# Will this change to a Trainium2 kernel pass its check?

The kernel runs 3 model parts in a row (qformer, siglip, santa) on the 8 cores of one Trainium2 chip. It is written with Tile and Bass and kept as a source tree under src/, which a build step joins into one file. The check builds it, runs it in the instruction-level simulator with the race detector on, and compares the outputs with a reference. The source before the change passes.

## The change

~~~diff
--- a/src/common/arena.py
+++ b/src/common/arena.py
@@ -14,6 +14,7 @@
     "wire": 33792,
     "out": 4096,
 }
+BANKS = ((0, 1), (2,), (3,), (4, 5), (6, 7))
 class Arena:
     def __init__(self, nc, slab):
         self.nc, self.base, self.at = nc, slab, {}
@@ -22,7 +23,10 @@
             self.at[name] = (offset, size)
             offset += size
         self.size = offset
-        self.banks = [nc.alloc_psum_tensor(f"bank{i}", [128, 512], F32) for i in range(8)]
+        self.banks = {}
+        for group in BANKS:
+            name = "bank" + "".join(map(str, group))
+            self.banks |= dict.fromkeys(group, nc.alloc_psum_tensor(name, [128, 512 * len(group)], F32))
     @staticmethod
     def total():
         return sum(ZONES.values())
@@ -43,7 +47,11 @@
             at += (need + 31) // 32 * 32
         return placed
     def f32(self, bank):
+        first = next(group[0] for group in BANKS if bank in group)
+        return self.banks[bank][:, (bank - first) * 512 : (bank - first + 1) * 512]
+    def bf16(self, bank):
+        return self.f32(bank).bitcast(BF16)
+    def wide(self, bank):
+        assert any(len(group) == 2 and group[0] == bank for group in BANKS)
         return self.banks[bank][:, :]
-    def bf16(self, bank):
-        return self.banks[bank][:, :].bitcast(BF16)
 
--- a/src/common/kit.py
+++ b/src/common/kit.py
@@ -13,7 +13,7 @@
         self.lines = Lines(tc)
         self.arena = Arena(nc, slab)
         self.place, self.line_up = self.arena.place, self.arena.line_up
-        self.f32, self.bf16 = self.arena.f32, self.arena.bf16
+        self.f32, self.bf16, self.wide = self.arena.f32, self.arena.bf16, self.arena.wide
         self.fixed = set()
         self.half = {}
     def read_half(self, engine):
--- a/src/qformer/cross.py
+++ b/src/qformer/cross.py
@@ -1,54 +1,41 @@
 from src.common.matmul import add_col, chain, copy, flips
-from src.common.softmax import inverse, share
+from src.common.softmax import expo, inverse, peak, share
 from src.qformer import config as c
 from src.qformer.selfattn import mix_head
 A, B, LOW = slice(0, 128), slice(128, 192), slice(0, 64)
-def queries(s, plan, bank, normed):
+COL = 3
+def queries(s, plan, bank):
     out = s.kit.f32(bank)
-    s.wait("pe", *normed)
     for at, cols in ((out[:, 0:128], A), (out[LOW, 128:256], B)):
         done = chain(s, at, [(plan.w_cq[:, t, cols], plan.x1T[:, t, :]) for t in range(c.TILES)])
     a = add_col(s, "dve", plan.cq_a[:, :], out[:, 0:128], plan.cols_a[:, 14:15], [done], scale=c.SCALE)
-    return a, add_col(s, "dve", plan.cq_b[:, :], out[LOW, 128:256], plan.cols_a[LOW, 15:16], scale=c.SCALE)
+    return a, add_col(s, "dve", plan.cq_b[:, :], out[LOW, 128:256], plan.cols_a[LOW, 15:16], scale=c.SCALE), done
 def head(plan, h):
     if h < 2:
         at = slice(h * 64, (h + 1) * 64)
         return plan.cq_a[at, :], plan.ck_a[at, :, :]
     return plan.cq_b[:, :], plan.ck_b[:, :, :]
-def scores(s, plan, banks, heads, after):
-    marks = []
-    for h in heads:
-        q, k = head(plan, h)
-        for i in range(2):
-            out = s.kit.f32(banks[2 * h + i])
-            marks.append(s.op("pe", after, s.kit.pe.matmul, out, q, k[:, i, :], start=True, stop=True))
-    return marks
-def peaks(s, plan, h, banks, scored):
-    kit, nb, at = s.kit, plan.soft.nb, 4 * h
-    col = lambda i: nb[:, at + i : at + i + 1]
+def scores(s, plan, h, bank, after):
+    q, k = head(plan, h)
+    s.wait("pe", *after)
     for i in range(2):
-        half = kit.f32(banks[2 * h + i])
-        top = s.op("dve", [scored[i]], kit.dve.tensor_reduce, col(i), half, kit.X, kit.ALU.max, negate=True)
-    return s.op("dve", [top], kit.dve.tensor_tensor, col(2), col(0), col(1), kit.ALU.min)
-def exponentials(s, plan, h, banks, top):
-    kit, soft, at, marks = s.kit, plan.soft, 4 * h, []
-    for i in range(2):
-        p, half, col = plan.cp[:, h, i * 512 : (i + 1) * 512], kit.f32(banks[2 * h + i]), slice(at + i, at + i + 1)
-        how = {"bias": soft.nb[:, at + 2 : at + 3], "scale": 1.0, "accum_out": soft.sm[:, col]}
-        marks.append(s.op("act", top, kit.act.activation, p, half, kit.ACT.Exp, **how))
-    return marks
-def spread(s, plan, h, exps):
-    kit, sm, at = s.kit, plan.soft.sm, 4 * h
-    col = lambda i: sm[:, at + i : at + i + 1]
-    total = s.op("dve", exps, kit.dve.tensor_tensor, col(2), col(0), col(1), kit.ALU.add)
-    done = inverse(s, plan.soft, slice(at + 2, at + 3), [total])
-    return share(s, "dve", plan.soft, at + 2, plan.cp[:, h, :], [done])
-def turn(s, plan, h, bank, shared, after=()):
-    spots = s.kit.bf16(bank)
-    cut = lambda t: slice(t * 128, (t + 1) * 128)
-    flipped = flips(s, [(spots[:, cut(t)], plan.cp[:, h, cut(t)]) for t in range(8)], [shared, *after])
-    rows = plan.cpT[:, h * 8 : (h + 1) * 8, :].rearrange("p k n -> p (k n)")
-    return lambda engine: copy(s, engine, rows, spots, [flipped])
-def mix(s, plan, banks, h, turned):
-    return mix_head(s, banks, plan.cv, plan.cpT, 8, h, [turned])
+        mark = s.op("pe", (), s.kit.pe.matmul, s.kit.f32(bank + i), q, k[:, i, :], start=True, stop=True)
+    return mark
+def soften(s, plan, h, bank, scored):
+    wide, col = s.kit.wide(bank), COL + h
+    top = peak(s, plan.soft, slice(col, col + 1), wide, [scored])
+    return expo(s, plan.soft, col, plan.cp[h][:, :], wide, [top])
+def spread(s, plan, h, exp):
+    col = COL + h
+    done = inverse(s, plan.soft, slice(col, col + 1), [exp])
+    return share(s, "dve", plan.soft, col, plan.cp[h][:, :], [done])
+def turn(s, plan, h, banks, shared):
+    rows, n, moved = plan.cpT[h][:, :, :].rearrange("p k n -> p (k n)"), 8 // len(banks), []
+    for i, bank in enumerate(banks):
+        spots, cut = s.kit.bf16(bank), lambda t: slice(t * 128, (t + 1) * 128)
+        flipped = flips(s, [(spots[:, cut(t)], plan.cp[h][:, cut(n * i + t)]) for t in range(n)], [shared])
+        moved.append((rows[:, n * i * 128 : n * (i + 1) * 128], spots[:, : n * 128], [flipped]))
+    return lambda *engines: [copy(s, engine, *move) for engine, move in zip(engines, moved)]
+def mix(s, plan, banks, h):
+    return mix_head(s, banks, plan.cv, [plan.cpT[h][:, t, :] for t in range(8)], h, ())
 
--- a/src/qformer/layer.py
+++ b/src/qformer/layer.py
@@ -48,22 +48,25 @@
         s.keep([started], plan.x, plan.b_o, kit.consts.eye, kit.consts.ones)
         s.rest(plan.mem, plan.memT, plan.w_ck, plan.w_o, kit.consts.zeros)
     stream.batch("w_cq", gate)
-THIRD = range(0, 7), range(7, 10), range(10, 11)
+THIRD = range(0, 7), range(7, 11)
 THIRD_BANK = 7
 def first_close(kit, plan, wires, stream):
+    stream.batch("vec2", kit.lines.opened + 1)
     with section(kit, "first_close") as s:
         picked = close.pick(s, plan, plan.all1)
+        s.gate(picked[0])
         projected = close.project(s, plan, FIRST, plan.mixT, plan.w_o, picked)
         paired, keys = [source.pair_weights(s, plan, half, w, "act") for half, w in enumerate((plan.w_ck, plan.w_cv))], []
         def fill():
             keys.append(source.keep_keys(s, plan, KEYS_BANK, source.keys(s, plan, KEYS_BANK, KEYS[1])))
             source.third_head(s, plan, THIRD_BANK, THIRD[0], paired)
         normed = close.norm(s, plan, FIRST, (0, 3), projected, plan.x1T, plan.cols_a, fill)
-        gate = s.gate(*keys)
-        third = source.third_head(s, plan, THIRD_BANK, THIRD[1])
+        third = source.keep_third(s, plan, THIRD_BANK, source.third_head(s, plan, THIRD_BANK, THIRD[1]))
         s.keep(keys, plan.ck_a)
+        s.keep(third[:1], plan.ck_b)
+        s.keep(third[1:], plan.v_2)
         s.banks(keys, KEYS_BANK)
-        s.banks([third], THIRD_BANK)
+        s.banks(third[1:], THIRD_BANK)
         s.keep([normed[2], normed[5]], plan.x1T)
         s.banks([normed[2]], 0)
         s.banks([normed[5]], 3)
@@ -71,68 +74,54 @@
         s.keep(picked, plan.all1)
         s.rest(plan.mixT, plan.xn, plan.w_o, plan.w_ck, plan.w_cv, plan.w_2, plan.memT)
         s.rest(plan.cols_a, *plan.stats.tensors, kit.consts.eye, kit.consts.power)
-    stream.batch("w_co", gate)
-    wires.swap("keys a", source.swap(plan, "keys a"))
-SCORES = (4, 5, 6, 7, 0, 1)
-CROSS_MIX = (5, 6)
+    for name in ("keys a", "keys b"):
+        wires.swap(name, source.swap(plan, name))
+SCORES = (4, 0, 6)
+VALUES = (2, 3)
+ASKED, BACK = 6, 7
 def cross_start(kit, plan, wires, stream):
     with section(kit, "cross_start") as s:
-        asked = cross.queries(s, plan, 2, ())
-        keys, values = source.keep_third(s, plan, THIRD_BANK, source.third_head(s, plan, THIRD_BANK, THIRD[2]))
-        gate = s.gate(keys)
-        scored = cross.scores(s, plan, SCORES, (0,), [asked[1]])
-        scored += cross.scores(s, plan, SCORES, (1,), [values])
-        third = source.turn_back(s, plan, 3, ())
-        evacs = [source.values(s, plan, 0, 0, "act"), source.values(s, plan, 2, 1, "dve")]
-        tops = [cross.peaks(s, plan, h, SCORES, scored[2 * h : 2 * h + 2]) for h in range(2)]
-        exps = cross.exponentials(s, plan, 0, SCORES, tops[:1])
-        out = [evac() for evac in evacs]
-        s.keep([keys], plan.ck_b)
-        s.keep([*out, third], plan.cv)
-        s.banks(out[:1], 0)
-        s.banks(out[1:], 1)
-        s.banks([asked[1]], 2)
-        s.banks([third], 3)
-        s.banks(exps[1:], 4, 5)
-        s.banks(tops[1:], 6, 7)
-        s.keep([asked[1]], plan.cq_a, plan.cq_b)
-        s.keep(exps, plan.cp, plan.soft.sm)
-        s.keep([exps[1], tops[1]], plan.soft.nb)
-        s.rest(plan.x1T, plan.w_cq, plan.cols_a, plan.ck_a, plan.v_2, plan.w_cv, plan.w_2, plan.memT, kit.consts.eye)
-    wires.swap("keys b", source.swap(plan, "keys b"))
-    stream.batch("vec2", gate)
+        *asked, done = cross.queries(s, plan, ASKED)
+        gate = s.gate(done)
+        back = source.turn_back(s, plan, BACK, ())
+        source.value(s, plan, 0, VALUES[0])
+        scored = [cross.scores(s, plan, 0, SCORES[0], asked), cross.scores(s, plan, 1, SCORES[1], ())]
+        first = source.value(s, plan, 1, VALUES[0])
+        scored.append(cross.scores(s, plan, 2, SCORES[2], [back]))
+        source.value(s, plan, 2, VALUES[1])
+        second = source.value(s, plan, 3, VALUES[1])
+        exps = [cross.soften(s, plan, 0, SCORES[0], scored[0])]
+        out = [source.keep_values(s, plan, 0, VALUES[0], "act", first)]
+        exps.append(cross.soften(s, plan, 1, SCORES[1], scored[1]))
+        out.append(source.keep_values(s, plan, 2, VALUES[1], "act", second))
+        turned = [cross.turn(s, plan, 0, (4,), cross.spread(s, plan, 0, exps[0]))]
+        exps.append(cross.soften(s, plan, 2, SCORES[2], scored[2]))
+        turned.append(cross.turn(s, plan, 1, (5,), cross.spread(s, plan, 1, exps[1])))
+        turned = [turned[0]("dve"), turned[1]("act")]
+        turned.append(cross.turn(s, plan, 2, (0, 1), cross.spread(s, plan, 2, exps[2]))("dve", "act"))
+        s.keep([back, *out], plan.cv)
+        s.banks(out[:1], VALUES[0])
+        s.banks(out[1:], VALUES[1])
+        s.banks([*turned[0], *turned[1]], 4, 5)
+        s.banks(turned[2], 0, 1)
+        s.banks(exps[2:], 6, 7)
+        for h in range(3):
+            s.keep(turned[h], plan.cpT[h])
+        s.keep(scored[1:2], plan.cq_a, plan.ck_a)
+        s.keep(scored[2:], plan.cq_b, plan.ck_b)
+        s.rest(*plan.cp, *plan.soft.tensors, kit.consts.eye)
+        s.rest(plan.x1T, plan.w_cq, plan.cols_a, plan.v_2, plan.w_cv, plan.memT)
+    stream.batch("w_up", gate)
     wires.swap("values", source.swap(plan, "values"))
-def cross_attention(kit, plan, wires, stream):
+def cross_attention(kit, plan, wires):
     with section(kit, "cross_attention") as s:
-        scored = cross.scores(s, plan, SCORES, (2,), ())
-        gate = s.gate(scored[1])
-        exps = [cross.exponentials(s, plan, 1, SCORES, ())]
-        first = cross.turn(s, plan, 0, 2, cross.spread(s, plan, 0, ()))
-        warm(s, 2, 4)
-        tops = cross.peaks(s, plan, 2, SCORES, scored)
-        turned = [first("act")]
-        exps.append(cross.exponentials(s, plan, 2, SCORES, [tops]))
-        second = cross.turn(s, plan, 1, 3, cross.spread(s, plan, 1, exps[0]))
-        turned.append(second("dve"))
-        warm(s, 3, 4)
-        marks = [cross.mix(s, plan, CROSS_MIX, h, turned[h]) for h in range(2)]
-        third = cross.turn(s, plan, 2, 4, cross.spread(s, plan, 2, exps[1]))
-        warm(s, 1, 7)
-        turned.append(third("dve"))
-        marks.append(cross.mix(s, plan, CROSS_MIX, 2, turned[2]))
-        mixed = selfattn.finish_mix(s, CROSS_MIX, marks, plan.cols_a[:, 16:18], plan.mix2)
+        marks = [cross.mix(s, plan, VALUES, h) for h in range(3)]
+        mixed = selfattn.finish_mix(s, VALUES, marks, plan.cols_a[:, 16:18], plan.mix2)
         s.keep(mixed, plan.mix2)
-        s.banks([mixed[0]], 5)
-        s.banks([mixed[1]], 6)
-        s.banks([exps[1][1], marks[2]], 0, 1, 7)
-        s.banks([turned[0]], 2)
-        s.banks([turned[1]], 3)
-        s.banks([turned[2]], 4)
-        s.keep([scored[1]], plan.cq_b, plan.ck_b)
-        s.keep([marks[2]], plan.cv, plan.cpT)
-        s.rest(plan.cp, plan.cols_a)
-        s.rest(*plan.soft.tensors, kit.consts.eye)
-    stream.batch("w_down", gate)
+        s.banks([mixed[0]], VALUES[0])
+        s.banks([mixed[1]], VALUES[1])
+        s.keep([marks[2]], plan.cv, *plan.cpT)
+        s.rest(plan.cols_a)
     wires.post("mix2", [gather(plan.all2[:, :, :], plan.mix2[:, :], ROWS)])
 def feed_forward(kit, plan, wires, stream, pack):
     consts, rows, sums, banks = kit.consts, (0, 1), (4, 7), (5, 6, 0, 1, 2, 3)
--- a/src/qformer/plan.py
+++ b/src/qformer/plan.py
@@ -26,8 +26,9 @@
             },
         ).items():
             setattr(self, name, tensor)
-        wide = {"cp": bf(128, c.HEADS, c.SOURCE), "cpT": bf(128, c.HEADS * 8, c.HALF)}
-        self.cp, self.cpT = lay("act", wide, at=3 * c.DIM * 2).values()
+        wide = {f"cp{h}": bf(128, c.SOURCE) for h in range(c.HEADS)} | {f"cpT{h}": bf(128, 8, c.HALF) for h in range(c.HEADS)}
+        wide = list(lay("act", wide, at=3 * c.DIM * 2).values())
+        self.cp, self.cpT = wide[: c.HEADS], wide[c.HEADS :]
         self.mem = kit.place("mem", "a0", 0, [128, 4, c.SOURCE_DIM])
         after = {"memT": bf(128, c.SOURCE_TILES, c.OWN), "w_2": bf(128, c.SOURCE_TILES, 128), "v_2": bf(128, c.OWN)}
         self.memT, self.w_2, self.v_2 = lay("a1", after).values()
--- a/src/qformer/selfattn.py
+++ b/src/qformer/selfattn.py
@@ -66,16 +66,17 @@
         if h:
             turned[h - 1] = copy(s, *turned[h - 1])
     turned[2] = copy(s, *turned[2])
-    marks = [mix_head(s, MIX, plan.v, plan.pT, 2, h, [turned[h], *v_marks]) for h in range(3)]
+    tiles = [[plan.pT[:, 2 * h + t, :] for t in range(2)] for h in range(3)]
+    marks = [mix_head(s, MIX, plan.v, tiles[h], h, [turned[h], *v_marks]) for h in range(3)]
     return marks, turned, finish_mix(s, MIX, marks, plan.cols_self[:, 4:6], plan.mix1)
 MIX = (6, 1)
-def mix_head(s, banks, v, p_turned, tiles, h, after):
+def mix_head(s, banks, v, tiles, h, after):
     low, high = slice(0, 64), slice(64, 128)
     first, second = s.kit.f32(banks[0]), s.kit.f32(banks[1])
     whole = [(first[(low, high)[h], 0:128], slice(0, 128))] if h < 2 else [(second[low, 0:64], low), (second[high, 0:64], high)]
     s.wait("pe", *after)
     for spot, positions in whole:
-        done = chain(s, spot, [(v[:, t, h * 64 : (h + 1) * 64], p_turned[:, tiles * h + t, positions]) for t in range(tiles)])
+        done = chain(s, spot, [(v[:, t, h * 64 : (h + 1) * 64], p[:, positions]) for t, p in enumerate(tiles)])
     return done
 def finish_mix(s, banks, marks, bias, out):
     first, second = s.kit.f32(banks[0])[:, 0:128], s.kit.f32(banks[1])[:, 0:64]
--- a/src/qformer/source.py
+++ b/src/qformer/source.py
@@ -29,13 +29,12 @@
     spots = s.kit.bf16(bank)[:, 0:256].rearrange("p (m n) -> p m n", m=4)
     flipped = flips(s, [(spots[:, m, :], plan.v_2[HIGH, m * 128 : (m + 1) * 128]) for m in range(4)], after, base=64)
     return copy(s, "act", plan.cv[:, 0:4, 128:192], spots, [flipped])
-def values(s, plan, m, bank, engine):
-    out = s.kit.f32(bank)
-    for i in range(2):
-        at = slice((m + i) * 128, (m + i + 1) * 128)
-        done = chain(s, out[:, i * 128 : (i + 1) * 128], [(plan.memT[:, t, at], plan.w_cv[:, t, 0:128]) for t in range(K)])
-    spots = out[:, 0:256].rearrange("p (i n) -> p i n", i=2)
-    return lambda: copy(s, engine, plan.cv[:, m : m + 2, 0:128], spots, [done])
+def value(s, plan, m, bank):
+    out, at = s.kit.f32(bank)[:, m % 2 * 128 : m % 2 * 128 + 128], slice(m * 128, (m + 1) * 128)
+    return chain(s, out, [(plan.memT[:, t, at], plan.w_cv[:, t, 0:128]) for t in range(K)])
+def keep_values(s, plan, m, bank, engine, done):
+    spots = s.kit.f32(bank)[:, 0:256].rearrange("p (i n) -> p i n", i=2)
+    return copy(s, engine, plan.cv[:, m : m + 2, 0:128], spots, [done])
 def swap(plan, name):
     if name == "values":
         return [(plan.cv[:, 4:8, :], plan.cv[:, 0:4, :])]
--- a/src/schedule.py
+++ b/src/schedule.py
@@ -33,7 +33,7 @@
         three = SantaPlan(kit, two.end)
         loads = [*qformer_source(kit, one), *siglip_source(kit, two), *santa_source(kit, three)]
         vectors = [*qformer_vectors(kit, one, two.pack), *siglip_vectors(kit, two), *santa_vectors(kit, two.pack)]
-        stream = Stream(kit, between(loads, vectors, "w_up"))
+        stream = Stream(kit, between(loads, vectors, "w_co"))
         wires = Exchange(kit, one.posts())
         start(kit, one, two, three)
         stream.batch("w_ck", flight=5)
@@ -41,7 +41,7 @@
         qformer.source_rows(kit, one, stream)
         qformer.first_close(kit, one, wires, stream)
         qformer.cross_start(kit, one, wires, stream)
-        qformer.cross_attention(kit, one, wires, stream)
+        qformer.cross_attention(kit, one, wires)
         plain([*siglip_rows(kit, two), *santa_rows(kit, three)], kit)
         qformer.feed_forward(kit, one, wires, stream, two.pack)
         qformer.hand_over(kit, one, wires, stream, thin_rows(kit, two))
~~~

## Review

Nothing has been read yet beyond the change itself, which regroups PSUM banks, moves work between the sections first_close, cross_start and cross_attention, and shifts the swap and stream batches. What do the sections before the changed ones in src/qformer/layer.py wait on, keep and release?

~~~text
$ cat -n src/qformer/layer.py | sed -n '1,80p'
1	from src.common.exchange import gather, scatter
2	from src.common.matmul import pace, preload, touch, warm
3	from src.common.order import section
4	from src.common.stream import small
5	from src.qformer import close, cross, fold, mlp, scalars, selfattn, source
6	from src.siglip import config as after
7	ROWS = "R p n -> S p R n"
8	FIRST = (6, 1)
9	def self_attention(kit, plan, wires):
10	    consts = kit.consts
11	    with section(kit, "self_attention") as s:
12	        warm(s, 10, 7)
13	        turned = selfattn.turn(s, plan)
14	        biased = scalars.self_attention(s, plan, 6)
15	        for engine in ("act", "dve"):
16	            s.wait(engine, biased)
17	        warm(s, 1, 7)
18	        scores, v_0, v_1 = selfattn.project(s, plan, turned)
19	        columns = scalars.first_close(s, plan, 2)
20	        exps, v_1 = selfattn.soften(s, plan, scores, v_1)
21	        columns = columns()
22	        marks, turned, mixed = selfattn.mix(s, plan, exps, (v_0, v_1))
23	        s.banks([columns], 2)
24	        s.banks(turned, 4, 0, 5, 3, 7)
25	        s.keep(mixed, plan.mix1)
26	        s.banks([mixed[0]], 6)
27	        s.banks([mixed[1]], 1)
28	        s.keep([marks[2]], plan.xs, plan.x, plan.xqT, plan.xsT, plan.w_q, plan.w_k, plan.w_v)
29	        s.keep([marks[2]], plan.q_a, plan.q_b, plan.k_a, plan.k_b)
30	        s.keep([marks[2]], plan.v, plan.p, plan.pT)
31	        s.rest(plan.cols_self, *plan.soft.tensors, consts.eye, consts.ones)
32	    wires.post("mix1", [gather(plan.all1[:, :, :], plan.mix1[:, :], ROWS)])
33	KEYS = range(0, 3), range(3, 11)
34	KEYS_BANK = 2
35	def source_rows(kit, plan, stream):
36	    with section(kit, "source_rows") as s:
37	        touched = touch(s, 3, plan.w_o[:, 5, 0:384])
38	        started = close.residual(s, FIRST, plan.b_o, plan.x)
39	        tiles = (0, 2, "act"), (1, 3, "dve"), (2, 4, "act"), (3, 0, "dve")
40	        out = [source.turn(s, plan, *tiles[0])]
41	        gate = s.gate(("pe", s.count["pe"]))
42	        out += [source.turn(s, plan, m, bank, engine) for m, bank, engine in tiles[1:]]
43	        out += [source.turn_rest(s, plan, m, bank, "dve") for m, bank in ((0, 7), (2, 5))]
44	        part = source.keys(s, plan, KEYS_BANK, KEYS[0], out[:4])
45	        for mark, bank in zip((*out, part), (2, 3, 4, 0, 7, 5, KEYS_BANK)):
46	            s.banks([mark], bank)
47	        s.banks([started], *FIRST)
48	        s.keep([started], plan.x, plan.b_o, kit.consts.eye, kit.consts.ones)
49	        s.rest(plan.mem, plan.memT, plan.w_ck, plan.w_o, kit.consts.zeros)
50	    stream.batch("w_cq", gate)
51	THIRD = range(0, 7), range(7, 10), range(10, 11)
52	THIRD_BANK = 7
53	def first_close(kit, plan, wires, stream):
54	    with section(kit, "first_close") as s:
55	        picked = close.pick(s, plan, plan.all1)
56	        projected = close.project(s, plan, FIRST, plan.mixT, plan.w_o, picked)
57	        paired, keys = [source.pair_weights(s, plan, half, w, "act") for half, w in enumerate((plan.w_ck, plan.w_cv))], []
58	        def fill():
59	            keys.append(source.keep_keys(s, plan, KEYS_BANK, source.keys(s, plan, KEYS_BANK, KEYS[1])))
60	            source.third_head(s, plan, THIRD_BANK, THIRD[0], paired)
61	        normed = close.norm(s, plan, FIRST, (0, 3), projected, plan.x1T, plan.cols_a, fill)
62	        gate = s.gate(*keys)
63	        third = source.third_head(s, plan, THIRD_BANK, THIRD[1])
64	        s.keep(keys, plan.ck_a)
65	        s.banks(keys, KEYS_BANK)
66	        s.banks([third], THIRD_BANK)
67	        s.keep([normed[2], normed[5]], plan.x1T)
68	        s.banks([normed[2]], 0)
69	        s.banks([normed[5]], 3)
70	        s.banks([normed[2], normed[5]], *FIRST)
71	        s.keep(picked, plan.all1)
72	        s.rest(plan.mixT, plan.xn, plan.w_o, plan.w_ck, plan.w_cv, plan.w_2, plan.memT)
73	        s.rest(plan.cols_a, *plan.stats.tensors, kit.consts.eye, kit.consts.power)
74	    stream.batch("w_co", gate)
75	    wires.swap("keys a", source.swap(plan, "keys a"))
76	SCORES = (4, 5, 6, 7, 0, 1)
77	CROSS_MIX = (5, 6)
78	def cross_start(kit, plan, wires, stream):
79	    with section(kit, "cross_start") as s:
80	        asked = cross.queries(s, plan, 2, ())
~~~

The lines show first_close gating its batch on keys at line 62 and the sections printed in full ending on keep, banks and rest calls, but what those calls do is not in them. How do section, gate, keep, rest, banks, op and wait in src/common/order.py create and enforce the orders?

~~~text
$ cat -n src/common/order.py | sed -n '1,80p'
1	from contextlib import contextmanager
2	ENGINES = ("pe", "act", "dve", "pool")
3	RING = 8
4	VECTORS = 3
5	class Lines:
6	    def __init__(self, tc):
7	        names = [*ENGINES, *(f"load{k}" for k in range(RING)), *(f"vec{k}" for k in range(VECTORS))]
8	        self.semaphores = {name: tc.alloc_semaphore(name) for name in names}
9	        self.gate, self.opened = tc.alloc_semaphore("gate"), 0
10	def whole(tensor):
11	    return tensor[tuple(slice(None) for _ in tensor.shape)]
12	class Section:
13	    def __init__(self, kit, lines, done):
14	        self.kit, self.lines, self.done = kit, lines, done
15	        self.count, self.reached, self.first, self.fixed = {}, {}, None, {}
16	        self.engines = {"pe": kit.pe, "act": kit.act, "dve": kit.dve, "pool": kit.pool, "sp": kit.sp}
17	    def mark(self, line, ins, by=1):
18	        ins.then_inc(self.lines[line], by)
19	        self.count[line] = self.count.get(line, 0) + by
20	        self.first = self.first or (line, self.count[line])
21	        return line, self.count[line]
22	    def wait(self, engine, *marks):
23	        for mark in marks:
24	            line, n = mark
25	            if self.reached.get((engine, line), 0) < n:
26	                self.engines[engine].wait_ge(self.lines[line], n)
27	                self.reached[engine, line] = n
28	    def op(self, engine, after, call, *args, **kwargs):
29	        self.wait(engine, *after)
30	        return self.mark(engine, call(*args, **kwargs))
31	    def gate(self, *marks):
32	        self.wait("pool", *marks)
33	        lines = self.kit.lines
34	        self.kit.pool.nop().then_inc(lines.gate, 1)
35	        lines.opened += 1
36	        return lines.opened
37	    def keep(self, marks, *tensors):
38	        for t in tensors:
39	            if id(t) in self.kit.fixed:
40	                self.fixed[id(t)] = t
41	        for line, n in marks:
42	            more = [whole(t) for t in tensors if id(t) not in self.fixed]
43	            self.done.setdefault((self.lines[line], n), []).extend(more)
44	    def rest(self, *tensors):
45	        self.keep([*self.count.items()], *tensors)
46	    def banks(self, marks, *numbers):
47	        self.keep(marks, *(self.kit.arena.banks[k] for k in numbers))
48	@contextmanager
49	def section(kit, name):
50	    done = {}
51	    with kit.tc.tile_critical(name=name, done=done):
52	        s = Section(kit, kit.lines.semaphores, done)
53	        yield s
54	        s.rest()
55	        if s.fixed:
56	            line, n = s.first
57	            done.setdefault((s.lines[line], n), []).extend(whole(t) for t in s.fixed.values())
~~~

Marks are counted per section from an empty table, gate makes pool wait and then adds one to a shared gate count, and banks passes whole bank tensors to the done table. Which files describe what tile_critical does with that table?

~~~text
$ grep -rnE 'tile_critical|done' lib/concourse
(library or docs, not printed)
~~~

The section code in src/common/order.py was shown; the loader side is still unread. How does src/common/stream.py turn the gate count into a wait, and in which queue order do the batches load, given that the change moves batches and shifts their gates?

~~~text
$ cat -n src/common/stream.py | sed -n '1,80p'
1	from src.common.order import RING, section
2	class Stream:
3	    def __init__(self, kit, loads):
4	        self.kit, self.todo, self.turn = kit, list(loads), 0
5	    def batch(self, until, gate=None, flight=RING):
6	        kit, started = self.kit, []
7	        with section(kit, "stream") as s:
8	            if gate is not None:
9	                kit.sp.wait_ge(kit.lines.gate, gate)
10	            name, vectors = None, {}
11	            while name != until:
12	                name, tensor, parts = self.todo.pop(0)
13	                if name.startswith("vec"):
14	                    vectors.setdefault(name, []).extend(t for t, _, _ in parts)
15	                    for _, dst, src in parts:
16	                        s.mark(name, kit.sp.dma_start(dst, src), 16)
17	                    continue
18	                marks = []
19	                for dst, src in parts:
20	                    line = f"load{self.turn % RING}"
21	                    self.turn += 1
22	                    if len(started) >= flight:
23	                        s.wait("sp", started[-flight])
24	                    started.append(s.mark(line, kit.sp.dma_start(dst, src), 16))
25	                    marks.append(started[-1])
26	                s.keep(marks, tensor)
27	            for line, tensors in vectors.items():
28	                s.keep([(line, s.count[line])], *unique(tensors))
29	def unique(tensors):
30	    return {id(tensor): tensor for tensor in tensors}.values()
31	def small(s, line, queue, loads):
32	    for _, dst, src in loads:
33	        mark = s.mark(line, s.engines[queue].dma_start(dst, src), 16)
34	    s.keep([mark], *unique(tensor for tensor, _, _ in loads))
35	def by_rows(name, tensor, src):
36	    return name, tensor, [(tensor[:, :, :], src.rearrange("(k p) n -> p k n", p=128))]
37	def by_blocks(name, tensor, src):
38	    return name, tensor, [(tensor[:, :, :], src.rearrange("(p k) n -> p k n", p=128))]
39	def row(tensor, src, at=0):
40	    rows, n = tensor.shape[0], src.shape[0]
41	    src = src.unsqueeze(0)
42	    return tensor, tensor[:, at : at + n], src if rows == 1 else src.to_broadcast([rows, n])
~~~

In src/common/stream.py a batch makes sp wait for a gate count and pops loads until the named one; the lib/ grep points to lib/concourse/tile_rust.pyi lines 302, 673 and 849 for tile_critical. What order of loads and batches does src/schedule.py set, with the moved batch vec2 queued before first_close?

~~~text
$ cat -n src/schedule.py | sed -n '1,75p'
1	from concourse import mybir
2	from concourse.bass import ds
3	from src.common.arena import Arena
4	from src.common.consts import Consts
5	from src.common.exchange import Exchange
6	from src.common.kit import Kit
7	from src.common.matmul import preload
8	from src.common.order import section
9	from src.common.stream import Stream, small
10	from src.qformer import layer as qformer
11	from src.qformer.loads import early_vectors
12	from src.qformer.loads import late_vectors as qformer_vectors
13	from src.qformer.loads import source as qformer_source
14	from src.qformer.plan import Plan as QformerPlan
15	from src.santa import layer as santa
16	from src.santa.loads import late_vectors as santa_vectors
17	from src.santa.loads import rows as santa_rows
18	from src.santa.loads import source as santa_source
19	from src.santa.plan import Plan as SantaPlan
20	from src.santa.plan import constants as santa_constants
21	from src.siglip import layer as siglip
22	from src.siglip.loads import late_vectors as siglip_vectors
23	from src.siglip.loads import rows as siglip_rows
24	from src.siglip.loads import source as siglip_source
25	from src.siglip.loads import thin_rows
26	from src.siglip.plan import Plan as SiglipPlan
27	def run(tc, ins, outs):
28	    with tc.nc.sbuf_tensor("slab", [128, Arena.total()], mybir.dt.uint8), tc.manual_schedule():
29	        kit = Kit(tc, ins, outs, tc.nc.sbuf_base - Arena.total())
30	        kit.consts = Consts(kit)
31	        one = QformerPlan(kit)
32	        two = SiglipPlan(kit, one.end)
33	        three = SantaPlan(kit, two.end)
34	        loads = [*qformer_source(kit, one), *siglip_source(kit, two), *santa_source(kit, three)]
35	        vectors = [*qformer_vectors(kit, one, two.pack), *siglip_vectors(kit, two), *santa_vectors(kit, two.pack)]
36	        stream = Stream(kit, between(loads, vectors, "w_up"))
37	        wires = Exchange(kit, one.posts())
38	        start(kit, one, two, three)
39	        stream.batch("w_ck", flight=5)
40	        qformer.self_attention(kit, one, wires)
41	        qformer.source_rows(kit, one, stream)
42	        qformer.first_close(kit, one, wires, stream)
43	        qformer.cross_start(kit, one, wires, stream)
44	        qformer.cross_attention(kit, one, wires, stream)
45	        plain([*siglip_rows(kit, two), *santa_rows(kit, three)], kit)
46	        qformer.feed_forward(kit, one, wires, stream, two.pack)
47	        qformer.hand_over(kit, one, wires, stream, thin_rows(kit, two))
48	        wires.close()
49	        wires = Exchange(kit, two.posts(one))
50	        qformer.rows_out(kit, one, wires)
51	        siglip.attend(kit, two, wires, stream, one.all_xn0T)
52	        qformer.output(kit, one, wires)
53	        siglip.feed_forward(kit, two, wires, stream, one.all_y0)
54	        santa.prepare(kit, three)
55	        siglip.hand_over(kit, two, wires, stream, three)
56	        wires.close()
57	        wires = Exchange(kit, three.posts(two))
58	        santa.columns(kit, three, wires, two.pack, two.all_xn3T)
59	        siglip.rows_out(kit, two, wires)
60	        santa.attend(kit, three, wires)
61	        siglip.output(kit, two, wires)
62	        santa.finish(kit, three, wires, two.x2_cols)
63	        wires.close()
64	        santa.output(kit, three)
65	def between(loads, vectors, name):
66	    at = [load[0] for load in loads].index(name) + 1
67	    return [*loads[:at], ("vec2", None, vectors), *loads[at:]]
68	def plain(loads, kit):
69	    assert len(loads) == 6
70	    for _, dst, src in loads:
71	        kit.sp.dma_start(dst, src)
72	def start(kit, one, two, three):
73	    with section(kit, "start") as s:
74	        zeros = kit.consts.fill(s)
75	        kit.read_half("dve")
~~~

The same grep pointed to lib/concourse/tile_rust.pyi line 849 for tile_critical with a done table. Where do the engines wait, and what does the done table promise to later sections?

~~~text
$ cat -n lib/concourse/tile_rust.pyi | sed -n '847,926p'
(library or docs, not printed)
~~~

The loads named by the qformer lists and the places of the tensors are still unread. At which offsets does src/qformer/plan.py place cp, cpT and the weights, and which tensors share those bytes?

~~~text
$ cat -n src/qformer/plan.py | sed -n '1,80p'
1	from src.common.arena import BF16, F32
2	from src.common.norm import Stats
3	from src.common.softmax import Soft
4	from src.qformer import config as c
5	class Plan:
6	    def __init__(self, kit):
7	        bf = lambda *shape: (list(shape), BF16)
8	        lay = kit.line_up
9	        for name, tensor in lay(
10	            "act",
11	            {
12	                "xs": bf(128, 2, c.DIM),
13	                "x": bf(128, c.DIM),
14	                "xqT": bf(128, c.TILES, c.HALF),
15	                "w_q": bf(128, c.TILES, c.COLS),
16	                "w_k": bf(128, c.TILES, c.COLS),
17	                "w_v": bf(128, c.TILES, c.COLS),
18	                "xsT": bf(128, c.TILES, c.POSITIONS),
19	                "q_a": bf(128, c.HALF),
20	                "q_b": bf(64, c.HALF),
21	                "k_a": bf(128, c.POSITIONS),
22	                "k_b": bf(64, c.POSITIONS),
23	                "v": bf(128, 2, c.COLS),
24	                "p": bf(128, c.HEADS, c.POSITIONS),
25	                "pT": bf(128, c.HEADS * 2, c.HALF),
26	            },
27	        ).items():
28	            setattr(self, name, tensor)
29	        wide = {"cp": bf(128, c.HEADS, c.SOURCE), "cpT": bf(128, c.HEADS * 8, c.HALF)}
30	        self.cp, self.cpT = lay("act", wide, at=3 * c.DIM * 2).values()
31	        self.mem = kit.place("mem", "a0", 0, [128, 4, c.SOURCE_DIM])
32	        after = {"memT": bf(128, c.SOURCE_TILES, c.OWN), "w_2": bf(128, c.SOURCE_TILES, 128), "v_2": bf(128, c.OWN)}
33	        self.memT, self.w_2, self.v_2 = lay("a1", after).values()
34	        self.w_ck, self.w_cv, self.w_o, self.w_co = lay(
35	            "a2",
36	            {
37	                "w_ck": bf(128, c.SOURCE_TILES, c.COLS),
38	                "w_cv": bf(128, c.SOURCE_TILES, c.COLS),
39	                "w_o": bf(128, c.TILES, c.DIM),
40	                "w_co": bf(128, c.TILES, c.DIM),
41	            },
42	        ).values()
43	        self.w_up, self.w_down = lay("a3", {"w_up": bf(128, c.TILES, c.HIDDEN), "w_down": bf(128, c.TILES, c.DIM)}).values()
44	        self.ck_a, self.ck_b, self.cv = lay(
45	            "kv", {"ck_a": bf(128, 2, c.OWN), "ck_b": bf(64, 2, c.OWN), "cv": bf(128, 8, c.COLS)}
46	        ).values()
47	        self.w_cq, self.mixT, self.xn, self.x1T, self.x2T, self.hid, self.cq_a, self.cq_b = lay(
48	            "row",
49	            {
50	                "w_cq": bf(128, c.TILES, c.COLS),
51	                "mixT": bf(128, c.TILES, c.HALF),
52	                "xn": bf(128, c.DIM),
53	                "x1T": bf(128, c.TILES, c.HALF),
54	                "x2T": bf(128, c.TILES, c.HALF),
55	                "hid": bf(128, c.TILES, c.HALF),
56	                "cq_a": bf(128, c.HALF),
57	                "cq_b": bf(64, c.HALF),
58	            },
59	        ).values()
60	        self.rows, self.wide = lay("act", {"rows0": ([32, c.DIM], F32), "wide0": bf(32, c.DIM)}, at=12288).values()
61	        self.wire(kit)
62	        self.vectors(kit)
63	    def wire(self, kit):
64	        bf = lambda *shape: (list(shape), BF16)
65	        placed = kit.line_up(
66	            "wire",
67	            {
68	                "mix1": bf(128, c.COLS),
69	                "all1": bf(128, 8, c.COLS),
70	                "mix2": bf(128, c.COLS),
71	                "all2": bf(128, 8, c.COLS),
72	                "part": bf(128, c.DIM),
73	                "parts": bf(128, c.DIM),
74	                "xn0T": bf(128, 32 * c.TILES),
75	                "all_xn0T": bf(128, 8, 32 * c.TILES),
76	                "y0": bf(32, c.DIM),
77	                "all_y0": bf(128, 2, c.DIM),
78	            },
79	        )
80	        for name, tensor in placed.items():
~~~

Lines 36 and 65 to 67 of src/schedule.py show the load order split at vec2, and the plan keeps cp and cpT at the same start in act. Open hazards: w_down loses its batch, vec2 is queued before first_close, swaps share a queue, paired banks, softmax columns. Where does feed_forward load and read w_down, and which banks does it take?

~~~text
$ cat -n src/qformer/layer.py | sed -n '108,187p'
108	        gate = s.gate(scored[1])
109	        exps = [cross.exponentials(s, plan, 1, SCORES, ())]
110	        first = cross.turn(s, plan, 0, 2, cross.spread(s, plan, 0, ()))
111	        warm(s, 2, 4)
112	        tops = cross.peaks(s, plan, 2, SCORES, scored)
113	        turned = [first("act")]
114	        exps.append(cross.exponentials(s, plan, 2, SCORES, [tops]))
115	        second = cross.turn(s, plan, 1, 3, cross.spread(s, plan, 1, exps[0]))
116	        turned.append(second("dve"))
117	        warm(s, 3, 4)
118	        marks = [cross.mix(s, plan, CROSS_MIX, h, turned[h]) for h in range(2)]
119	        third = cross.turn(s, plan, 2, 4, cross.spread(s, plan, 2, exps[1]))
120	        warm(s, 1, 7)
121	        turned.append(third("dve"))
122	        marks.append(cross.mix(s, plan, CROSS_MIX, 2, turned[2]))
123	        mixed = selfattn.finish_mix(s, CROSS_MIX, marks, plan.cols_a[:, 16:18], plan.mix2)
124	        s.keep(mixed, plan.mix2)
125	        s.banks([mixed[0]], 5)
126	        s.banks([mixed[1]], 6)
127	        s.banks([exps[1][1], marks[2]], 0, 1, 7)
128	        s.banks([turned[0]], 2)
129	        s.banks([turned[1]], 3)
130	        s.banks([turned[2]], 4)
131	        s.keep([scored[1]], plan.cq_b, plan.ck_b)
132	        s.keep([marks[2]], plan.cv, plan.cpT)
133	        s.rest(plan.cp, plan.cols_a)
134	        s.rest(*plan.soft.tensors, kit.consts.eye)
135	    stream.batch("w_down", gate)
136	    wires.post("mix2", [gather(plan.all2[:, :, :], plan.mix2[:, :], ROWS)])
137	def feed_forward(kit, plan, wires, stream, pack):
138	    consts, rows, sums, banks = kit.consts, (0, 1), (4, 7), (5, 6, 0, 1, 2, 3)
139	    stream.batch("w_v of siglip", kit.lines.opened + 1)
140	    with section(kit, "feed_forward") as s:
141	        preload(s, kit.ACT.Gelu_apprx_tanh)
142	        close.residual_turned(s, rows, plan.b_co, plan.x1T)
143	        columns = scalars.second_close(s, plan, 5), pack.turn(s, 2, "dve")
144	        mlp.start(s, plan, sums)
145	        touch(s, 3, plan.w_co[:, 5, 0:384])
146	        pace(s, 3, 3)
147	        picked = close.pick(s, plan, plan.all2)
148	        s.keep(picked, plan.all2)
149	        s.gate(picked[0])
150	        projected = close.project(s, plan, rows, plan.mixT, plan.w_co, picked)
151	        gate = s.gate(projected[1])
152	        s.keep(projected, plan.w_co)
153	        s.wait("pe", *columns)
154	        normed = close.norm(s, plan, rows, (2, 3), projected, plan.x2T, plan.cols_c, lambda: pace(s, 8, 5))
155	        hid = [mlp.up(s, plan, pack, 0, banks[0], normed), mlp.up(s, plan, pack, 1, banks[1])]
156	        mlp.residual(s, plan, sums)
157	        for m in range(2, 6):
158	            hid.append(mlp.up(s, plan, pack, m, banks[m]))
159	            mlp.down(s, plan, m - 2, sums, hid[m - 2])
160	        mlp.down(s, plan, 4, sums, hid[4])
161	        summed = mlp.down(s, plan, 5, sums, hid[5])
162	        out = mlp.finish(s, plan, sums, summed)
163	        s.keep(out, plan.part)
164	        s.banks([out[0]], 4)
165	        s.banks([out[1]], 7)
166	        s.banks([hid[5]], 5, 6, 0, 1, 3)
167	        s.rest(plan.x1T, plan.x2T, plan.mixT, plan.xn, plan.w_up, plan.w_down, plan.hid, plan.b_co, plan.b_down)
168	        s.rest(pack.cols, plan.cols_c, *plan.stats.tensors, consts.eye, consts.power, consts.eye4, consts.ones, consts.ones4)
169	        s.banks([hid[5]], 2)
170	        pace(s, 9, 5)
171	    stream.batch("w_o a of siglip", gate)
172	    wires.post("parts", [scatter(plan.parts[:, :], plan.part[:, :], "R (S r) n -> S (R r) n")])
173	def hand_over(kit, plan, wires, stream, thin):
174	    consts = kit.consts
175	    with section(kit, "fold") as s:
176	        preload(s, kit.ACT.Exp)
177	        small(s, "vec1", "act", thin)
178	        summed, rows = fold.rows(s, plan, (5, 6))
179	        gate = s.gate(summed[0])
180	        s.keep(summed[1:], plan.parts)
181	        pace(s, 15, 1)
182	        done = fold.hand_over(s, plan, 0, after.EPS, rows)
183	        s.keep(rows, plan.y0)
184	        s.keep([done], plan.xn0T)
185	        s.banks([done], 0, 5, 6)
186	        s.rest(plan.rows, plan.wide, plan.y0, plan.g_m, plan.b_m, *plan.stats.tensors[:4])
187	        s.rest(consts.fold, consts.eye, consts.power)
~~~

Line 139 queues the batch up to "w_v of siglip" behind a gate that line 149 opens inside feed_forward, which reads w_down; with cross_attention's batch gone, w_down likely travels there. Do docs say whether a tile_critical body's waits for earlier loads stand at its entry or at the reading instruction?

~~~text
$ grep -rnE 'tile_critical|critical (body|section)|`done`|done=' docs
(library or docs, not printed)
~~~

The grep pointed to docs/trainium-docs/programming-models/02-tile.md lines 118 to 160 for the rules with a done table, partly cut off; values count from the section's entry, and a tile under several keys needs every key. Do the waits of such a section stand at the entry or at the reading instruction?

~~~text
$ cat -n docs/trainium-docs/programming-models/02-tile.md | sed -n '118,172p'
(library or docs, not printed)
~~~

How does src/common/exchange.py signal swaps, and can keys a and keys b back to back share a count?

~~~text
$ cat -n src/common/exchange.py | sed -n '1,80p'
1	from concourse import mybir
2	from concourse.libnrt import PhysicalAddress, get_dma_mask_from_physical, logical_to_physical_core_id
3	from src.common.mesh import CORES
4	GROUP = [list(range(CORES))]
5	NODE = 128
6	class Exchange:
7	    def __init__(self, kit, posts):
8	        self.kit, self.posts = kit, posts
9	        shared = [ap for aps in posts.values() for ap in aps]
10	        self.context = kit.tc.collective(replica_groups=GROUP, shared_outs=shared, sems=len(posts))
11	        self.cc = self.context.__enter__()
12	        self.slots = dict(zip(posts, self.cc.sems, strict=True))
13	    def post(self, name, sends):
14	        total = 0
15	        for kind, dst, src, pattern, sizes in sends:
16	            form = {kind: pattern, "sizes": sizes}
17	            total += self.cc.remote_dma_broadcast_einops(dst, src, remote_sem=self.slots[name], **form)
18	        self.cc.wait_inc(self.slots[name], total, acquire=list(self.posts[name]))
19	    def swap(self, name, sends):
20	        for arm in self.kit.tc.SwitchCoreId([mybir.EngineType.Pool], n=NODE):
21	            route = self.route(arm.logical, arm.logical ^ 1)
22	            for dst, src in sends:
23	                self.cc.remote_dma(dst, src, remote_sem=self.slots[name], **route)
24	            total = len(sends) * engines(route)
25	        self.cc.wait_inc(self.slots[name], total, acquire=list(self.posts[name]))
26	    def to_first(self, name, sends):
27	        slot = self.slots[name]
28	        for arm in self.kit.tc.SwitchCoreId([mybir.EngineType.Pool], n=NODE):
29	            rank = arm.logical % CORES
30	            for dst, src in sends(rank):
31	                self.cc.remote_dma(dst, src, remote_sem=slot, **self.route(arm.logical, arm.logical - rank))
32	            if rank == 0:
33	                total = sum(len(sends(r)) * engines(self.route(r, 0)) for r in range(CORES))
34	                self.cc.wait_inc(slot, total, acquire=list(self.posts[name]))
35	    def store_on_first(self, dst, src):
36	        for arm in self.kit.tc.SwitchCoreId([mybir.EngineType.SP], n=NODE):
37	            if arm.logical % CORES == 0:
38	                self.kit.sp.dma_start(dst, src)
39	    @staticmethod
40	    def route(here, there):
41	        source, target = logical_to_physical_core_id(here), logical_to_physical_core_id(there)
42	        address = PhysicalAddress.from_phys(target)
43	        mask = get_dma_mask_from_physical(source, target)
44	        return {"pid": address.pnc, "routing_id": address.rid, "dma_engine_mask": mask}
45	    def close(self):
46	        self.context.__exit__(None, None, None)
47	def engines(route):
48	    return bin(route["dma_engine_mask"]).count("1")
49	def gather(dst, src, pattern, **sizes):
50	    return "repeat", dst, src, pattern, sizes
51	def scatter(dst, src, pattern, **sizes):
52	    return "rearrange", dst, src, pattern, sizes
~~~

Lines 10 to 25 of src/common/exchange.py give each swap its own semaphore, so keys a and keys b cannot share a count. Open: in which order keep_third reads bank 7 into ck_b and v_2, whether vec2's tensors lie on bytes first_close uses, where w_down stands in the loads, whether mlp.start reads it, and how peak and expo are called. Which lines show these?

~~~text
$ grep -rnE 'plan\.(v_2|ck_b)\[|"(cols|b|g)_[a-z0-9]+"|Soft\(|Stats\(|def (late_vectors|keep_third|start|down|residual)\(|row\(|"w_(up|down|co)"|(w_down|b_down)\[|peak\(|expo\(|return (keys|.*ck_b|.*v_2)' src/qformer
src/qformer/selfattn.py:52:    tops = [peak(s, soft, slice(h, h + 1), scores[h][0], [scores[h][1]]) for h in range(3)]
src/qformer/selfattn.py:53:    exps = [expo(s, soft, h, p[:, h, :], scores[h][0], [tops[h]]) for h in range(3)]
src/qformer/cross.py:17:    return plan.cq_b[:, :], plan.ck_b[:, :, :]
src/qformer/layer.py:74:    stream.batch("w_co", gate)
src/qformer/layer.py:135:    stream.batch("w_down", gate)
src/qformer/source.py:24:def keep_third(s, plan, bank, done):
src/qformer/source.py:26:    k_out = add_col(s, "act", plan.ck_b[:, 0, :], out[LOW, :], plan.cols_a[LOW, 13:14], [done])
src/qformer/source.py:27:    return k_out, copy(s, "act", plan.v_2[HIGH, :], out[HIGH, :])
src/qformer/source.py:30:    flipped = flips(s, [(spots[:, m, :], plan.v_2[HIGH, m * 128 : (m + 1) * 128]) for m in range(4)], after, base=64)
src/qformer/mlp.py:5:def start(s, plan, banks):
src/qformer/mlp.py:7:def residual(s, plan, banks):
src/qformer/mlp.py:13:    return s.op("act", [done], s.kit.act.activation, plan.hid[:, m, :], out, ACT.Gelu_apprx_tanh, bias=pack.col("b_up", m))
src/qformer/mlp.py:14:def down(s, plan, m, banks, hid):
src/qformer/mlp.py:16:    pairs = [(rows.region(s.kit, bank), plan.w_down[:, m, at]) for bank, at in zip(banks, CHUNKS)]
src/qformer/close.py:8:def residual(s, banks, bias, x):
src/qformer/plan.py:40:                "w_co": bf(128, c.TILES, c.DIM),
src/qformer/plan.py:43:        self.w_up, self.w_down = lay("a3", {"w_up": bf(128, c.TILES, c.HIDDEN), "w_down": bf(128, c.TILES, c.DIM)}).values()
src/qformer/plan.py:94:        items = {name: row(c.COLS) for name in ("b_q", "b_k", "b_v", "b_cq", "b_ck", "b_cv")}
src/qformer/plan.py:95:        items |= {name: row(c.DIM) for name in ("b_o", "b_co", "b_down", "g_a", "b_a", "g_c", "b_c")}
src/qformer/plan.py:97:        items |= dict.fromkeys(("g_m", "b_m"), ([32, c.DIM], BF16))
src/qformer/plan.py:102:        self.soft = Soft(kit, "qs", "vec", at, 128, 12)
src/qformer/plan.py:103:        self.stats = Stats(kit, "qn", "vec", at + Soft.size(12), 128, 3)
src/qformer/loads.py:5:    rows = lambda *names: [row(getattr(plan, name), ins["qformer_" + name]) for name in names]
src/qformer/loads.py:6:    return rows("b_k", "b_q", "b_v"), rows("b_ck", "g_a", "b_a", "b_cq", "b_cv", "b_o")
src/qformer/loads.py:17:    yield "w_co", plan.w_co, mix_rows(plan.w_co, ins["qformer_w_co"])
src/qformer/loads.py:18:    yield load(by_blocks, "w_up")
src/qformer/loads.py:19:    yield load(by_rows, "w_down")
src/qformer/loads.py:20:def late_vectors(kit, plan, pack):
src/qformer/loads.py:22:    yield from pack.load_flat("b_up", ins["qformer_b_up"])
src/qformer/loads.py:23:    for name in ("b_co", "b_down", "g_m", "b_m", "g_c", "b_c"):
src/qformer/loads.py:24:        yield row(getattr(plan, name), ins["qformer_" + name])
~~~

Lines 26 and 27 of src/qformer/source.py show both bank 7 reads on act, ck_b before v_2; loads.py puts w_down after w_up. Line 102 of plan.py sizes Soft with 12, and selfattn.py calls peak and expo in the same form. mlp.start's body and the exact bytes of vec2's tensors were not shown. Does the changed kernel pass?

## Verdict

1. The change pairs PSUM banks, moves the softmax and turns into cross_start, and moves loads earlier or later.
2. Pairs: order.py lines 46-47 list the tensor; a tensor under several keys needs all of them. Bank 7 is released by third[1]; source.py lines 26-27 put both reads on act in order.
3. Bank reuse in cross_start: scores of head 2 follow asked (bank 6) and back (bank 7). Turn 0 follows exps[0], turn 1 follows exps[1], and turn 2 follows exps[2], each through spread, so the flips overwrite scores already read.
4. Weighing most: w_down lost its batch. loads.py lines 17-19 order w_co, w_up, w_down, so layer.py line 139 now loads it behind the gate of line 149. If the wait for w_down stands at mlp.down (line 159), it follows that gate, and no cycle is seen; mlp.start's body is open, likely only bias.
5. vec2 before first_close: its gate opens at picked[0]. The old source loaded it after first_close, so that section does not depend on it. A byte overlap with first_close is open, likely absent; loads.py line 23 names other vectors.
6. Swaps: exchange.py line 12 gives each its own semaphore; ck_b is kept at third[0].
7. Softmax columns 3 to 5 fit Soft's 12. cp and cpT keep their start. Outcome: passes.

Forecast: passes.

## The check

~~~text
tile_stack_qformer_siglip_santa.py: 40 modules, 1854 lines
Relative error of output 0 in the simulator: 4.840e-03
Relative error of output 1 in the simulator: 5.902e-03
Relative error of output 2 in the simulator: 6.660e-03
1 passed
~~~

## What the pass rests on

The check passed, with relative errors from 4.840e-03 to 6.660e-03. The new order in cross_start puts the turn of v_2 and head 2's second score half into bank 7, guarded by back. Does anything in the new cross_start besides that wait hold the PE until the copy out of bank 7 is finished?

~~~text
$ cat -n src/qformer/layer.py | sed -n '79,128p'
79	SCORES = (4, 0, 6)
80	VALUES = (2, 3)
81	ASKED, BACK = 6, 7
82	def cross_start(kit, plan, wires, stream):
83	    with section(kit, "cross_start") as s:
84	        *asked, done = cross.queries(s, plan, ASKED)
85	        gate = s.gate(done)
86	        back = source.turn_back(s, plan, BACK, ())
87	        source.value(s, plan, 0, VALUES[0])
88	        scored = [cross.scores(s, plan, 0, SCORES[0], asked), cross.scores(s, plan, 1, SCORES[1], ())]
89	        first = source.value(s, plan, 1, VALUES[0])
90	        scored.append(cross.scores(s, plan, 2, SCORES[2], [back]))
91	        source.value(s, plan, 2, VALUES[1])
92	        second = source.value(s, plan, 3, VALUES[1])
93	        exps = [cross.soften(s, plan, 0, SCORES[0], scored[0])]
94	        out = [source.keep_values(s, plan, 0, VALUES[0], "act", first)]
95	        exps.append(cross.soften(s, plan, 1, SCORES[1], scored[1]))
96	        out.append(source.keep_values(s, plan, 2, VALUES[1], "act", second))
97	        turned = [cross.turn(s, plan, 0, (4,), cross.spread(s, plan, 0, exps[0]))]
98	        exps.append(cross.soften(s, plan, 2, SCORES[2], scored[2]))
99	        turned.append(cross.turn(s, plan, 1, (5,), cross.spread(s, plan, 1, exps[1])))
100	        turned = [turned[0]("dve"), turned[1]("act")]
101	        turned.append(cross.turn(s, plan, 2, (0, 1), cross.spread(s, plan, 2, exps[2]))("dve", "act"))
102	        s.keep([back, *out], plan.cv)
103	        s.banks(out[:1], VALUES[0])
104	        s.banks(out[1:], VALUES[1])
105	        s.banks([*turned[0], *turned[1]], 4, 5)
106	        s.banks(turned[2], 0, 1)
107	        s.banks(exps[2:], 6, 7)
108	        for h in range(3):
109	            s.keep(turned[h], plan.cpT[h])
110	        s.keep(scored[1:2], plan.cq_a, plan.ck_a)
111	        s.keep(scored[2:], plan.cq_b, plan.ck_b)
112	        s.rest(*plan.cp, *plan.soft.tensors, kit.consts.eye)
113	        s.rest(plan.x1T, plan.w_cq, plan.cols_a, plan.v_2, plan.w_cv, plan.memT)
114	    stream.batch("w_up", gate)
115	    wires.swap("values", source.swap(plan, "values"))
116	def cross_attention(kit, plan, wires):
117	    with section(kit, "cross_attention") as s:
118	        marks = [cross.mix(s, plan, VALUES, h) for h in range(3)]
119	        mixed = selfattn.finish_mix(s, VALUES, marks, plan.cols_a[:, 16:18], plan.mix2)
120	        s.keep(mixed, plan.mix2)
121	        s.banks([mixed[0]], VALUES[0])
122	        s.banks([mixed[1]], VALUES[1])
123	        s.keep([marks[2]], plan.cv, *plan.cpT)
124	        s.rest(plan.cols_a)
125	    wires.post("mix2", [gather(plan.all2[:, :, :], plan.mix2[:, :], ROWS)])
126	def feed_forward(kit, plan, wires, stream, pack):
127	    consts, rows, sums, banks = kit.consts, (0, 1), (4, 7), (5, 6, 0, 1, 2, 3)
128	    stream.batch("w_v of siglip", kit.lines.opened + 1)
~~~

The listing of cross_start in src/qformer/layer.py names back as the mark passed to head 2's scores. Do add_col, chain, copy and flips in src/common/matmul.py add waits of their own on the PE that would still order the copy out of bank 7 before head 2's scores?

~~~text
$ cat -n src/common/matmul.py | sed -n '1,70p'
1	from concourse import mybir
2	ALU = mybir.AluOpType
3	ACT = mybir.ActivationFunctionType
4	def chain(s, out, pairs, after=(), start=True, stop=True, each=None):
5	    s.wait("pe", *after)
6	    last = len(pairs) - 1
7	    for i, (lhs_t, rhs) in enumerate(pairs):
8	        if each:
9	            s.wait("pe", each[i])
10	        ins = s.kit.pe.matmul(out, lhs_t, rhs, start=start and i == 0, stop=stop and i == last)
11	    return s.mark("pe", ins)
12	def flips(s, moves, after=(), base=0):
13	    s.wait("pe", *after)
14	    for out, in_ in moves:
15	        rows = slice(base, base + in_.shape[0])
16	        ins = s.kit.pe.transpose(out, in_, s.kit.consts.eye[rows, rows])
17	    return s.mark("pe", ins)
18	def columns(s, bank, pieces, out):
19	    kit = s.kit
20	    for col, first, row in pieces:
21	        spot = kit.f32(bank)[first : first + row.shape[1], col : col + 1]
22	        ins = kit.pe.matmul(spot, row, kit.consts.ones[:, 0:1], start=True, stop=True)
23	    made = s.mark("pe", ins)
24	    return lambda engine: copy(s, engine, out[:, :], kit.f32(bank)[:, : out.shape[1]], [made])
25	def add_col(s, engine, out, in_, col, after=(), scale=None):
26	    if engine == "act":
27	        return s.op("act", after, s.kit.act.activation, out, in_, ACT.Identity, bias=col)
28	    call = s.engines[engine].tensor_scalar
29	    if scale is None:
30	        return s.op(engine, after, call, out, in_, col, None, ALU.add)
31	    return s.op(engine, after, call, out, in_, col, scale, ALU.add, ALU.mult)
32	def preload(s, func, after=()):
33	    consts = s.kit.consts
34	    mark = s.op("act", after, s.kit.act.activation, consts.spill[:, :], consts.zeros[:, 0:1], func)
35	    s.keep([mark], consts.spill)
36	    if s.kit.fixed:
37	        s.keep([mark], consts.zeros)
38	    return mark
39	def warm(s, n, bank):
40	    zeros = s.kit.consts.zeros
41	    for _ in range(n):
42	        ins = s.kit.pe.matmul(s.kit.f32(bank), zeros[:, :128], zeros[:, :], start=True, stop=True)
43	    mark = s.mark("pe", ins)
44	    s.keep([mark], zeros)
45	    return mark
46	def touch(s, bank, weights):
47	    zeros, n = s.kit.consts.zeros, weights.shape[1]
48	    return chain(s, s.kit.f32(bank)[:, :n], [(zeros[:, :128], weights)])
49	PAUSE = 300
50	def pace(s, rounds, bank):
51	    kit, zeros = s.kit, s.kit.consts.zeros
52	    if s.count.get("pe"):
53	        s.wait("pe", ("pe", s.count["pe"]))
54	    kit.pe.nop(cycle_cnt=1)
55	    for k in range(rounds):
56	        ins = kit.pe.matmul(kit.f32(bank), zeros[:, :128], zeros[:, :], start=True, stop=True)
57	        if k < rounds - 1:
58	            kit.pe.nop(cycle_cnt=PAUSE)
59	    paced = s.mark("pe", ins)
60	    s.banks([paced], bank)
61	    s.keep([paced], zeros)
62	    return paced
63	def affine_col(s, engine, out, in_, gain, bias, after=()):
64	    if engine == "act":
65	        return s.op("act", after, s.kit.act.activation, out, in_, ACT.Identity, bias=bias, scale=gain)
66	    return s.op(engine, after, s.engines[engine].tensor_scalar, out, in_, gain, bias, ALU.mult, ALU.add)
67	def copy(s, engine, out, in_, after=(), scale=None):
68	    if scale is not None and engine != "act":
69	        return s.op(engine, after, s.engines[engine].tensor_scalar, out, in_, scale, None, ALU.mult)
70	    if engine == "act":
~~~

Between lines 86 and 90 the PE waits for asked, two dve marks, and chain and flips add waits for the marks given and no others, so back at line 90 is the one wait seen there that orders the copy out of bank 7. Does the race detector report head 2's scores against that copy when the mark is taken away?

Line 90 makes the PE wait for back, the act copy of the turned v_2 from bank 7 into cv, before head 2's scores write banks 6 and 7. The lines read between 86 and 90 hold no other wait of the PE on that act mark: line 88 waits for dve marks. Without it the second score matmul may overwrite bank 7 while act still reads the turned values, so the race detector should name a write after read without order.

~~~diff
--- a/src/qformer/layer.py
+++ b/src/qformer/layer.py
@@ -87,7 +87,7 @@
         source.value(s, plan, 0, VALUES[0])
         scored = [cross.scores(s, plan, 0, SCORES[0], asked), cross.scores(s, plan, 1, SCORES[1], ())]
         first = source.value(s, plan, 1, VALUES[0])
-        scored.append(cross.scores(s, plan, 2, SCORES[2], [back]))
+        scored.append(cross.scores(s, plan, 2, SCORES[2], ()))
         source.value(s, plan, 2, VALUES[1])
         second = source.value(s, plan, 3, VALUES[1])
         exps = [cross.soften(s, plan, 0, SCORES[0], scored[0])]
~~~

The build should succeed and the simulator should likely stop with a PsumBankConflict: the PE's score matmul of head 2 into bank 7 against the act copy that reads the turned v_2 there.

~~~text
tile_stack_qformer_siglip_santa.py: 40 modules, 1854 lines
E   concourse.bass_interp.WorkerRaceCondition: Worker process crashed during simulation: 3 (exit code 1), 4 (exit code 1), 5 (exit code 1), 6 (exit code 1), 7 (exit code 1), 8 (exit code 1)
E   Worker 3 raised bass_rust.PsumBankConflict: PSUM bank conflict (core 2): PE WRITE(bank67) and the earlier Activation READ(bank67) both use PSUM bank 7, partitions 0-31, and nothing orders them: the earlier instruction is Activation instruction #31 and engine PE is only synchronized with Activation instructions through #30. Two engines may not access one 2048-byte PSUM bank within the same 32-partition quadrant at the same time, reads included and whether or not their bytes overlap (here partitions 0-127 on Activation and 0-127 on PE): the bank is one single-ported RAM per partition and the hardware does not arbitrate. On trn2 the NEFF runs to completion and NRT reports TRAINIUM_NC_ERROR_TYPE_PSUM_COLLISION (NRT_EXEC_COMPLETED_WITH_ERR, code 1004), a colliding read can return corrupted data and a colliding Activation or DVE write is mostly dropped; measured for every pairing of a PE write, an Activation read or write and a DVE read or write in one block, clean across quadrants and across banks. Order the two with a semaphore wait, or put them on different banks. (neuron-cc's sched
E   Prior Instruction I-1019 : ACT Activation wait:S[pe]>=43 out=[dt.bfloat16@timed_kernel/cv_138_set+128:[[1536, 128], [192, 4], [1, 64]]] in=[dt.bfloat16@bank67_set+1024:[[2048, 128], [1, 256]], 0, 1, 0] func=ActivationFunctionType.Copy  update:S[act]++1 layer=timed_kernel
E   Current Instruction I-1049 :  PE Matmult out=[dt.float32@bank67_set+512:[[1024, 128], [1, 512]]] in=[dt.bfloat16@timed_kernel/ck_b_137_set+512:[[1024, 64], [1, 512]], dt.bfloat16@timed_kernel/cq_b_146_set:[[128, 64], [1, 128]]] start_tensor_calc=True stop_tensor_calc=True tile_size=(64, 128) tile_position=(0, 0)  update:S[pe]++1 layer=timed_kernel
E   Prior READ AP: PhysicalAccessPattern(ap=[[2048, 128], [1, 256]], offset=1024, dtype=dt.bfloat16, dynamic_ap_info=None, memref='bank67', memsetref='bank67_set', shape_register=None, bass_ap=None)
E   Current WRITE AP: PhysicalAccessPattern(ap=[[1024, 128], [1, 512]], offset=512, dtype=dt.float32, dynamic_ap_info=None, memref='bank67', memsetref='bank67_set', shape_register=None, bass_ap=None)
E   Prior Instruction Traceback:
E     File "test_sim_stack_qformer_siglip_santa.py", line 1161, in test_tile_stack_qformer_siglip_santa
E       _rtest()
E     File "test_sim_stack_qformer_siglip_santa.py", line 867, in test_tile_stack_qformer_siglip_santa
E       _ret = tile_stack_qformer_siglip_santa_kernel(tc, ins, outs)
E     File "src/main.py:6, in tile_stack_qformer_siglip_santa_kernel
E       schedule__run(tc, ins, outs)
E     File "src/schedule.py:43, in schedule__run
E       qformer_layer__cross_start(kit, one, wires, stream)
E     File "src/qformer/layer.py:86, in qformer_layer__cross_start
E       back = qformer_source__turn_back(s, plan, qformer_layer__BACK, ())
E     File "src/qformer/source.py:31, in qformer_source__turn_back
E       return common_matmul__copy(s, "act", plan.cv[:, 0:4, 128:192], spots, [flipped])
E     File "src/common/matmul.py:71, in common_matmul__copy
E       return s.op("act", after, s.kit.act.activation, out, in_, common_matmul__ACT.Copy, scale=1.0 if scale is None else scale)
E     File "src/common/order.py:30, in op
E       return self.mark(engine, call(*args, **kwargs))
E   Current Instruction Traceback:
E     File "test_sim_stack_qformer_siglip_santa.py", line 1161, in test_tile_stack_qformer_siglip_santa
E       _rtest()
E     File "test_sim_stack_qformer_siglip_santa.py", line 867, in test_tile_stack_qformer_siglip_santa
E       _ret = tile_stack_qformer_siglip_santa_kernel(tc, ins, outs)
E     File "src/main.py:6, in tile_stack_qformer_siglip_santa_kernel
E       schedule__run(tc, ins, outs)
E     File "src/schedule.py:43, in schedule__run
E       qformer_layer__cross_start(kit, one, wires, stream)
E     File "src/qformer/layer.py:90, in qformer_layer__cross_start
E       scored.append(qformer_cross__scores(s, plan, 2, qformer_layer__SCORES[2], ()))
E     File "src/qformer/cross.py:22, in qformer_cross__scores
E       mark = s.op("pe", (), s.kit.pe.matmul, s.kit.f32(bank + i), q, k[:, i, :], start=True, stop=True)
E     File "src/common/order.py:30, in op
E       return self.mark(engine, call(*args, **kwargs))
E   (The other workers' errors are in this exception's `raised`, and on stderr.)
1 failed
~~~

## Why

In src/qformer/layer.py, line 86 turns v_2 through bank 7 on the PE, and an act copy moves it into cv. Line 90 makes the PE wait for that copy's mark, back, before head 2's scores are written to banks 6 and 7. With this wait the check passed; with [back] replaced by an empty tuple, the one edit of that run, it failed: worker 3's PsumBankConflict named the act read and the PE write in bank 7, with nothing ordering them. The runs do not isolate the later w_down load, the earlier vec2 batch, the moved swaps or the paired banks. In these runs, PE scores that reuse bank 7 after an act copy out of it held where the PE waited for that copy's mark, and failed where that wait was taken away.

Read before the verdict: src/qformer/layer.py:1-80, src/common/order.py:1-80, src/common/stream.py:1-80, src/schedule.py:1-75, lib/concourse/tile_rust.pyi:847-926, src/qformer/plan.py:1-80, src/qformer/layer.py:108-187, docs/trainium-docs/programming-models/02-tile.md:118-172, src/common/exchange.py:1-80.
